# Will this change to a Trainium2 kernel pass its check?

The kernel runs 3 model parts in a row (ditl, mixerb, mamba370) on the 8 cores of one Trainium2 chip. It is written with Tile and Bass and kept as a source tree under src/, which a build step joins into one file. The check builds it, runs it in the instruction-level simulator with the race detector on, and compares the outputs with a reference. The source before the change passes.

## The change

~~~diff
--- a/src/ditl/loads.py
+++ b/src/ditl/loads.py
@@ -7,8 +7,8 @@
     for load in (
         (sb("d.condb"), [(sb("d.condb")[:], ins["ditl_cond"][:, :].rearrange("o (p f) -> (o p) f", f=1))]),
         tile(0),
+        tile(1),
         (sb("d.wmod01"), [(sb("d.wmod01")[:], wmod[:, 0:4])]),
-        tile(1),
         tile(2),
         tile(3),
     ):
@@ -18,10 +18,8 @@
         (rows[0:1, :], ctx.row("ditl_b_q")),
         (rows[1:2, :], ctx.row("ditl_b_k")),
         (rows[2:10, :], ctx.rows("ditl_b_up")),
-    ]), (sb("d.bmodb"), [
-        (sb("d.bmodb")[:, 0:2], ins["ditl_b_mod"][0:2048].rearrange("(v p k) -> p v k", v=2, k=8)),
-        (sb("d.bmodb")[:, 2:4], ins["ditl_b_mod"][3072:5120].rearrange("(v k p) -> p v k", v=2, p=128)),
-    ])])
+        (rows[10:26, :], ins["ditl_b_mod"][3072:5120].rearrange("(o p) -> o p", p=128)),
+    ]), (sb("d.bmodb"), [(sb("d.bmodb")[:], ins["ditl_b_mod"][0:2048].rearrange("(v p k) -> p v k", v=2, k=8))])])
     burst([(sb("d.w" + n), [(sb("d.w" + n)[:], ins["ditl_w_" + n][:, :].rearrange("(p k) f -> p k f", k=8))]) for n in ("q", "k", "v")])
     bmod = ins["ditl_b_mod"][:].rearrange("(o v p) -> o v p", o=1, p=1024)
     burst([
--- a/src/ditl/mod.py
+++ b/src/ditl/mod.py
@@ -15,10 +15,11 @@
     return ctx.exchange.gather(
         ctx.sb("d.modg")[0:8, 2048 * c : 2048 * c + 2048], ctx.sb("d.modrow")[0:128:32, c, :], "R g f -> S R (g f)")
 def bias(ctx):
-    nc, raw, cols = ctx.nc, ctx.sb("d.bmodb"), ctx.sb("d.bmodc")
-    for v in range(2):
-        nc.vector.tensor_copy(cols[:, 2 * v], raw[:, 2 * v])
-        nc.vector.tensor_single_scalar(cols[:, 2 * v + 1], raw[:, 2 * v + 1], 1.0, OP.add)
+    nc, cols, vec = ctx.nc, ctx.sb("d.bmodc"), ctx.sb("d.vec.cols")
+    nc.vector.tensor_copy(cols[:, 0], ctx.sb("d.bmodb")[:, 0])
+    nc.vector.tensor_single_scalar(cols[:, 1], ctx.sb("d.bmodb")[:, 1], 1.0, OP.add)
+    nc.gpsimd.tensor_copy(cols[:, 2], vec[:, 10:18])
+    nc.gpsimd.tensor_single_scalar(cols[:, 3], vec[:, 18:26], 1.0, OP.add)
 def columns(ctx, bank, dst, second):
     nc, sb = ctx.nc, ctx.sb
     b = ctx.bank(bank, (P, 2, 8), F32, "modc")
--- a/src/ditl/plan.py
+++ b/src/ditl/plan.py
@@ -3,7 +3,7 @@
 from src.common.types import BF16, F32, P
 def regions():
     r = Region
-    return vectors.regions("d.vec", 10, "start", "d.norm", "d.ffn") + [
+    return vectors.regions("d.vec", 26, "start", "d.norm", "d.ffn") + [
         *(r(f"d.in{m}", (P, 1024), BF16, "start", "d.norm") for m in range(4)),
         r("d.condb", (P, 1), BF16, "start", "start"),
         r("d.cond", (P, 2), F32, "start", "start"),
@@ -13,7 +13,7 @@
         r("d.modrow", (P, 3, 512), BF16, "start", "d.attn"),
         r("d.modg", (8, 6144), BF16, "start", "d.ffn"),
         r("d.bmod", (1, 2, 1024), BF16, "start", "d.ffn"),
-        r("d.bmodb", (P, 4, 8), BF16, "start", "d.norm"),
+        r("d.bmodb", (P, 2, 8), BF16, "start", "d.norm"),
         r("d.bmodc", (P, 4, 8), F32, "d.norm", "d.attn"),
         r("d.mod01", (P, 16), F32, "d.norm", "d.norm"),
         r("d.mod34", (P, 16), F32, "d.attn", "d.proj"),
--- a/src/ditl/scores.py
+++ b/src/ditl/scores.py
@@ -10,10 +10,7 @@
         warm.fill(ctx, fill)
         nmax = sb("d.nmax")[:, 4 * h + m : 4 * h + m + 1]
         nc.vector.tensor_reduce(nmax, bank[:], AX.X, OP.max, negate=True)
-        if h == 0:
-            nc.scalar.activation(sb("d.dmax")[:, h, m], sb("c.ident")[:], ACT.Copy, scale=nmax)
-        else:
-            nc.gpsimd.tensor_single_scalar(sb("d.dmax")[:, h, m], sb("c.ident")[:], nmax, OP.mult)
+        nc.gpsimd.tensor_single_scalar(sb("d.dmax")[:, h, m], sb("c.ident")[:], nmax, OP.mult)
 def exponentials(ctx, h):
     nc, sb = ctx.nc, ctx.sb
     for n in range(4):
--- a/src/mamba370/loads.py
+++ b/src/mamba370/loads.py
@@ -11,8 +11,10 @@
         pieces.append((rows[8 + 4 * f : 12 + 4 * f, :], taps[:, 2048 + 128 * f : 2176 + 128 * f]))
     cols = [(sb("s.hcolb")[0:P:32, i : i + 1], ins["mamba370_" + n][:].rearrange("(p o) -> p o", o=1)) for i, n in enumerate(("dt_bias", "a_log"))]
     return [(rows, pieces), (sb("s.skip4"), [(sb("s.skip4")[:], ctx.row("mamba370_skip"))]), (sb("s.hcolb"), cols)]
+def out(ctx):
+    ctx.stream.burst([(ctx.sb("s.wo"), [(ctx.sb("s.wo")[:], ctx.tiles(ctx.ins["mamba370_w_o"][:, :]))])])
 def weights(ctx, hold=None):
-    ins, sb, w = ctx.ins, ctx.sb, ctx.sb("s.w")
+    ins, w = ctx.ins, ctx.sb("s.w")
     pid = ctx.stream.pid(ctx.nc.sync)
     ctx.stream.burst([
         (w, [
@@ -21,6 +23,5 @@
             (w[:, :, PUT:GATE], ctx.tiles(ins["mamba370_w_u"][:, 2048:2304])),
             (w[:, :, GATE:DT], ctx.tiles(ins["mamba370_w_z"][:, :])),
         ]),
-        (sb("s.wo"), [(sb("s.wo")[:], ctx.tiles(ins["mamba370_w_o"][:, :]))]),
     ], hold=hold)
 
--- a/src/mamba370/plan.py
+++ b/src/mamba370/plan.py
@@ -6,11 +6,11 @@
     r = Region
     return vectors.regions("s.vec", 26, EARLY, "d.out", "s.proj") + [
         r("s.w", (P, 8, 776), BF16, SINCE, "s.scan"),
-        r("s.wo", (P, 2, 1024), BF16, SINCE, "s.out"),
-        r("s.skip4", (1, 4), BF16, EARLY, "d.out"),
-        r("s.skiprow", (1, 256), BF16, EARLY, "d.out"),
+        r("s.wo", (P, 2, 1024), BF16, "d.ffn", "s.out"),
+        r("s.skip4", (1, 4), BF16, EARLY, "m.tok0"),
+        r("s.skiprow", (1, 256), BF16, EARLY, "m.tok0"),
         r("s.skip", (P, 2), F32, EARLY, "s.scan"),
-        r("s.hcolb", (P, 2), BF16, EARLY, "d.out"),
+        r("s.hcolb", (P, 2), BF16, EARLY, "m.tok0"),
         r("s.hcol", (P, 4), F32, EARLY, "s.scan"),
         r("s.wdt", (P, 8, P), BF16, EARLY, "s.scan"),
         r("s.diag", (P, 16, P), BF16, EARLY, "s.scan"),
--- a/src/mamba370/prep.py
+++ b/src/mamba370/prep.py
@@ -1,4 +1,3 @@
-from src.common import vectors
 from src.common.types import ACT, F32, OP, P
 from src.mamba370.config import DT
 def weights(ctx):
@@ -10,28 +9,29 @@
         nc.vector.tensor_tensor(w[:, k, 0 : DT + 4], w[:, k, 0 : DT + 4], w[:, 6 + k, 0 : DT + 4], OP.add)
         nc.vector.tensor_single_scalar(wo[:, k], wo[:, k], vec[:, 24 + k : 25 + k], OP.mult)
     nc.vector.tensor_copy(sb("s.wdt")[:, :, 0:P:32], w[:, :, DT : DT + 4])
+def constants(ctx):
+    nc, sb, neg = ctx.nc, ctx.sb, ctx.sb("s.neg")
+    nc.gpsimd.memset(sb("s.hcolb")[:], 0.0)
+    nc.gpsimd.memset(neg[:], 0.0)
+    nc.gpsimd.affine_select(out=neg[:], in_=neg[:], pattern=[[1, P]], compare_op=OP.is_ge, fill=-1e30, base=0, channel_multiplier=-1)
+    nc.gpsimd.memset(sb("s.minus")[:], -1.0)
+    nc.gpsimd.memset(sb("s.onesf")[:], 1.0)
+    nc.gpsimd.memset(sb("s.u")[:, :, 0:4], 0.0)
+    nc.gpsimd.memset(sb("s.wdt")[:], 0.0)
 def taps(ctx):
     nc, sb = ctx.nc, ctx.sb
     for i in range(16):
         nc.gpsimd.tensor_scalar(sb("s.diag")[:, i], sb("c.ident")[:], sb("s.vec.cols")[:, i : i + 1], 0.5, OP.mult, OP.mult)
-    nc.gpsimd.memset(sb("s.u")[:, :, 0:4], 0.0)
-    nc.gpsimd.memset(sb("s.wdt")[:], 0.0)
-def heads(ctx, bank):
+def heads(ctx):
     nc, sb = ctx.nc, ctx.sb
-    vectors.columns(ctx, "s.vec", bank)
-    neg, hcol, skip = sb("s.neg"), sb("s.hcol"), sb("s.skiprow")
-    nc.gpsimd.memset(neg[:], 0.0)
-    nc.gpsimd.affine_select(out=neg[:], in_=neg[:], pattern=[[1, P]], compare_op=OP.is_ge, fill=-1e30, base=0, channel_multiplier=-1)
+    nc.scalar.activation(sb("s.hcol")[:, 2:3], sb("s.hcolb")[:, 1:2], ACT.Exp)
+    nc.vector.tensor_copy(sb("s.hcol")[:, 0:1], sb("s.hcolb")[:, 0:1])
     nc.vector.tensor_copy(sb("s.eye")[:], sb("c.ident")[:, 0:P:32])
-    nc.vector.memset(sb("s.minus")[:], -1.0)
-    nc.vector.memset(sb("s.onesf")[:], 1.0)
-    nc.vector.memset(hcol[:], 0.0)
-    for h in range(4):
-        nc.vector.tensor_copy(hcol[32 * h : 32 * h + 1, 0:2], sb("s.hcolb")[32 * h : 32 * h + 1, :])
-    nc.scalar.activation(hcol[:, 2:3], hcol[:, 1:2], ACT.Exp)
-    nc.vector.tensor_copy(skip[:].rearrange("p (h e) -> p h e", e=64), sb("s.skip4")[:].unsqueeze(2).to_broadcast([1, 4, 64]))
+def skip(ctx, bank):
+    nc, sb, row = ctx.nc, ctx.sb, ctx.sb("s.skiprow")
+    nc.vector.tensor_copy(row[:].rearrange("p (h e) -> p h e", e=64), sb("s.skip4")[:].unsqueeze(2).to_broadcast([1, 4, 64]))
     b = ctx.bank(bank, (P, 2), F32, "skip")
     for f in range(2):
-        nc.tensor.matmul(b[:, f : f + 1], skip[:, 128 * f : 128 * f + 128], sb("c.ones")[0:1, 0:1], start=True, stop=True)
+        nc.tensor.matmul(b[:, f : f + 1], row[:, 128 * f : 128 * f + 128], sb("c.ones")[0:1, 0:1], start=True, stop=True)
     nc.vector.tensor_copy(sb("s.skip")[:], b[:])
 
--- a/src/mamba370/proj.py
+++ b/src/mamba370/proj.py
@@ -1,6 +1,6 @@
 from src.common.types import ACT, F32, OP, P
 from src.mamba370.config import GATE
-U_BANKS, CONV_BANKS, Z_BANK = {2: 1, 3: 2, 0: 3, 1: 1}, {2: 4, 3: 5, 0: 4, 1: 5}, 6
+U_BANKS, CONV_BANKS, Z_BANK = {2: 1, 3: 2, 0: 3, 1: 4}, {2: 5, 3: 6, 0: 4, 1: 5}, 6
 def moving(ctx, k):
     return ctx.sb("s.nG")[:, :, k, :].rearrange("p r (a i) -> p a r i", a=2)
 def multiply(ctx, out, weights):
--- a/src/mamba370/scan.py
+++ b/src/mamba370/scan.py
@@ -1,5 +1,5 @@
 from src.common.types import ACT, BF16, F32, OP, P
-RUN_BANKS, LINK_BANK, V_BANK, MIX_BANKS = (0, 1, 2, 3), 4, 5, (6, 4)
+RUN_BANKS, LINK_BANK, V_BANK, MIX_BANKS = (0, 1, 2, 3), 4, 5, (4, 5)
 def exponents(ctx):
     nc, sb = ctx.nc, ctx.sb
     run, neg, minus = sb("s.runT"), sb("s.neg"), sb("s.minus")
--- a/src/mamba370/steps.py
+++ b/src/mamba370/steps.py
@@ -1,10 +1,10 @@
 from src.common.types import ACT, F32, OP, P
 from src.mamba370.proj import multiply
-BANK = 0
+DT_BANK, COL_BANK = 0, 6
 def start(ctx):
     nc, sb = ctx.nc, ctx.sb
     t, hcol = sb("s.tmp"), sb("s.hcol")
-    bank = ctx.bank(BANK, (P, 256), F32, "dt")
+    bank = ctx.bank(DT_BANK, (P, 256), F32, "dt")
     multiply(ctx, bank[:], sb("s.wdt"))
     nc.scalar.activation(t[:, 0], bank[:], ACT.Abs, bias=hcol[:, 0:1])
     nc.scalar.activation(t[:, 1], t[:, 0], ACT.Exp, scale=-1.0)
@@ -18,7 +18,7 @@
     nc.vector.tensor_tensor_scan(sb("s.runT")[:], sb("s.onesf")[:], t[:, 0], 0.0, OP.mult, OP.add)
 def columns(ctx):
     nc, sb = ctx.nc, ctx.sb
-    bank = ctx.bank(BANK, (P, 2, 8), F32, "col")
+    bank = ctx.bank(COL_BANK, (P, 2, 8), F32, "col")
     for a in range(2):
         for i, src in enumerate((sb("s.dtT"), sb("s.runT"))):
             nc.tensor.matmul(bank[:, a, 4 * i : 4 * i + 4], src[:, 128 * a : 128 * a + 128], sb("s.eye")[:], start=True, stop=True)
--- a/src/mixerb/plan.py
+++ b/src/mixerb/plan.py
@@ -2,8 +2,8 @@
 from src.common.arena import Region
 from src.common.types import BF16, F32, P
 from src.mixerb.config import BLOCKS, COLS
-SMALL, SINCE = "start", "d.ffn"
-DOWN_SINCE = {0: "d.ffn", 1: "d.ffn"}
+SMALL = "start"
+UP_SINCE, DOWN_SINCE = {0: "start", 1: "d.ffn"}, {0: "d.proj", 1: "d.ffn"}
 def regions():
     r = Region
     out = [
@@ -16,14 +16,14 @@
         out += [
             r(f"m.g{n}", (P, COLS), BF16, SMALL, tok),
             r(f"m.b{n}", (P, COLS), BF16, SMALL, tok),
-            r(f"m.wtu{n}", (P, 2, 384), BF16, SINCE, tok),
-            r(f"m.wtd{n}", (P, 3, P), BF16, SINCE, tok),
+            r(f"m.wtu{n}", (P, 2, 384), BF16, UP_SINCE[n], tok),
+            r(f"m.wtd{n}", (P, 3, P), BF16, UP_SINCE[n], tok),
             r(f"m.btd{n}", (1, P), BF16, SMALL, tok),
-            r(f"m.wup{n}", (P, 6, 768), BF16, SINCE, ch),
+            r(f"m.wup{n}", (P, 6, 768), BF16, UP_SINCE[n], ch),
             r(f"m.wdn{n}", (P, 6, 768), BF16, DOWN_SINCE[n], ch),
             r(f"m.bdn{n}", (1, 768), BF16, SMALL, ch),
             r(f"m.bc{n}", (P, 6), BF16, SMALL, "m.tok0"),
-            r(f"m.bup{n}", (P, 6), F32, SINCE, ch),
+            r(f"m.bup{n}", (P, 6), F32, "d.ffn", ch),
             r(f"m.st{n}", (P, 2, 6), F32, tok, ch),
             r(f"m.mv{n}", (P, 4), F32, tok, tok),
             r(f"m.mw{n}", (P, 4), F32, tok, ch),
--- a/src/schedule.py
+++ b/src/schedule.py
@@ -27,6 +27,7 @@
     ditl_loads.first(ctx)
     nc.scalar.preload_act_table(ACT.Exp)
     consts.build(ctx)
+    mamba_prep.constants(ctx)
     fold.build(ctx)
     mod.silu(ctx)
     ex.open([sb("d.modg")])
@@ -35,7 +36,8 @@
     ditl_loads.proj(ctx)
     ditl_loads.up(ctx)
     ctx.stream.burst(mamba_loads.small(ctx) + mixer_loads.small(ctx, 0) + mixer_loads.small(ctx, 1))
-    warm.fill(ctx, 16)
+    mixer_loads.up(ctx, 0)
+    warm.fill(ctx, 14)
     norm_in.stats(ctx)
     norm_in.normalize(ctx)
     vectors.columns(ctx, "d.vec", 2)
@@ -43,10 +45,14 @@
     mod.columns(ctx, 1, sb("d.mod01"), 0)
     warm.fill(ctx, 4)
     project = qkv.Project(ctx)
+    ex.open([sb("d.modg")])
     for k in range(8):
         norm_in.transpose(ctx, k)
         if k > 2:
             project.add(k - 3)
+    mod.partial(ctx, 1, 3, nc.scalar.copy)
+    mod.partial(ctx, 2, 4, nc.scalar.copy)
+    ex.arrive(mod.gather(ctx, 1) + mod.gather(ctx, 2), [sb("d.modg")])
     for k in range(5, 8):
         project.add(k)
     project.finish()
@@ -55,11 +61,7 @@
     warm.fill(ctx, 3)
     scores.maxima(ctx, 0, 0)
     scores.maxima(ctx, 1, 0)
-    ex.open([sb("d.modg")])
     scores.exponentials(ctx, 0)
-    mod.partial(ctx, 1, 5, nc.vector.tensor_copy)
-    mod.partial(ctx, 2, 6, nc.vector.tensor_copy)
-    ex.arrive(mod.gather(ctx, 1) + mod.gather(ctx, 2), [sb("d.modg")])
     scores.exponentials(ctx, 1)
     attend.values(ctx, 0)
     ex.open([sb("d.mixG")])
@@ -70,30 +72,32 @@
     mod.state_rows(ctx, 5, sb("d.mod2"))
     mod.columns(ctx, 6, sb("d.mod34"), 1)
     proj.own_rows(ctx, 3)
-    warm.fill(ctx, 5, sb("d.mixT")[:])
+    warm.fill(ctx, 3, sb("d.mixT")[:])
 def ditl_feed_forward(ctx):
     nc, sb, ex = ctx.nc, ctx.sb, ctx.exchange
     ditl_loads.down(ctx, proj.project(ctx))
+    mixer_loads.down(ctx, 0)
     norm_mid.normalize(ctx)
     ex.open([sb("d.h2G")])
     warm.fill(ctx, 4)
     norm_mid.send(ctx)
     warm.fill(ctx, 1, sb("d.n2S")[:, 7].rearrange("p k t -> p (k t)"))
     mod.all_rows(ctx, (3, 4), sb("d.mod5"))
-    mamba_prep.heads(ctx, 6)
+    vectors.columns(ctx, "s.vec", 6)
+    mamba_prep.heads(ctx)
     nc.scalar.preload_act_table(ACT.Gelu_apprx_tanh)
-    warm.fill(ctx, 8)
+    warm.fill(ctx, 5)
     begun = up.up(ctx)
     ditl_out.fold(ctx)
     mamba_prep.taps(ctx)
-    mixer_loads.up(ctx, 0, begun)
-    mixer_loads.down(ctx, 0)
-    mixer_loads.up(ctx, 1)
+    mixer_loads.up(ctx, 1, begun)
+    mixer_loads.down(ctx, 1)
+    mamba_loads.out(ctx)
     ex.open([sb("d.partG")])
     down.down(ctx)
     mixer_prep.turn(ctx, 0, 6)
     mixer_prep.fold(ctx, 0, 6)
-    warm.fill(ctx, 4)
+    warm.fill(ctx, 3)
     ex.open([sb("m.xG0"), sb("m.hG0"), sb("d.y0G")], sems=3)
     ditl_out.finish(ctx)
 def mixer(ctx):
@@ -110,15 +114,15 @@
             ex.arrive(ditl_out.send(ctx, 2), [sb("d.y0G")], sem=2)
             mixer_prep.turn(ctx, 1, 4)
             mixer_prep.fold(ctx, 1, 4)
+            mamba_prep.skip(ctx, 4)
         else:
             mamba_prep.weights(ctx)
-        warm.fill(ctx, 11, h[:])
+        warm.fill(ctx, 5, h[:])
         begun = token.up(ctx, n)
         banks = token.down(ctx, n)
         channel.normalize(ctx, n, banks)
         if n == 0:
-            mixer_loads.down(ctx, 1, begun)
-            mamba_loads.weights(ctx)
+            mamba_loads.weights(ctx, begun)
         else:
             ditl_out.store(ctx)
         warm.fill(ctx, 8)
@@ -141,33 +145,34 @@
     ex.arrive(mamba_norm.send(ctx, 0), [sb("s.nG")], block=True)
     channel.fold_rows(ctx, 1, 2)
     ex.arrive(mixer_out.send(ctx, 1), [sb("m.y1G")], sem=1)
-    warm.fill(ctx, 13, sb("s.nT")[:].rearrange("p k t -> p (k t)"))
+    warm.fill(ctx, 6, sb("s.nT")[:].rearrange("p k t -> p (k t)"))
     steps.start(ctx)
     nc.scalar.preload_act_table(ACT.Exp)
     mamba_proj.features(ctx, 2)
     mamba_proj.features(ctx, 3)
+    mamba_proj.conv(ctx, 2)
     steps.run(ctx)
     mamba_proj.features(ctx, 0)
-    mamba_proj.conv(ctx, 2)
     mamba_proj.conv(ctx, 3)
     mamba_proj.features(ctx, 1)
+    exponents = scan.exponents(ctx)
+    steps.columns(ctx)
     mamba_proj.conv(ctx, 0)
-    steps.columns(ctx)
-    exponents = scan.exponents(ctx)
+    scan.fade(ctx, 0, exponents)
     mamba_proj.conv(ctx, 1)
-    scan.fade(ctx, 0, exponents)
+    scan.link(ctx)
     scan.fade(ctx, 1, exponents)
-    scan.link(ctx)
-    mamba_proj.gate(ctx, 0)
     scan.scaled_values(ctx)
     scan.weigh(ctx, 0)
+    mamba_proj.gate(ctx, 0)
     scan.weigh(ctx, 1)
     scan.fade(ctx, 2, exponents)
-    scan.fade(ctx, 3, exponents)
     scan.mix(ctx, 0)
     mamba_proj.gate(ctx, 1)
+    scan.fade(ctx, 3, exponents)
     scan.weigh(ctx, 2)
     scan.weigh(ctx, 3)
+    warm.fill(ctx, 4)
     scan.mix(ctx, 1)
     mixer_out.store(ctx)
     ex.open([sb("s.partG0"), sb("s.partG1")], sems=2)
~~~

## Review

The diff moves loads, banks and exchange openings in src/schedule.py. Which calls stand between the moved lines?

~~~text
$ cat -n src/schedule.py | sed -n '14,93p'
14	        sbuf, psum = arena.open_pools(stack, tc)
15	        last = STAGES[-1]
16	        regions = consts.regions(last) + fold.regions(last) + ditl_plan.regions() + mixer_plan.regions() + mamba_plan.regions()
17	        ctx = Ctx(tc, ins, outs, arena.Arena(sbuf, psum, regions, STAGES))
18	        stack.enter_context(tc.manual_schedule(engines={ENG.PE, ENG.Activation, ENG.DVE, ENG.Pool, ENG.SP}))
19	        ditl_start(ctx)
20	        ditl_attention(ctx)
21	        ditl_feed_forward(ctx)
22	        mamba(ctx, mixer(ctx))
23	        ctx.exchange.close()
24	def ditl_start(ctx):
25	    nc, sb, ex = ctx.nc, ctx.sb, ctx.exchange
26	    ctx.stream.pid(nc.vector)
27	    ditl_loads.first(ctx)
28	    nc.scalar.preload_act_table(ACT.Exp)
29	    consts.build(ctx)
30	    fold.build(ctx)
31	    mod.silu(ctx)
32	    ex.open([sb("d.modg")])
33	    mod.partial(ctx, 0, 0, nc.scalar.copy)
34	    ex.arrive(mod.gather(ctx, 0), [sb("d.modg")])
35	    ditl_loads.proj(ctx)
36	    ditl_loads.up(ctx)
37	    ctx.stream.burst(mamba_loads.small(ctx) + mixer_loads.small(ctx, 0) + mixer_loads.small(ctx, 1))
38	    warm.fill(ctx, 16)
39	    norm_in.stats(ctx)
40	    norm_in.normalize(ctx)
41	    vectors.columns(ctx, "d.vec", 2)
42	    mod.bias(ctx)
43	    mod.columns(ctx, 1, sb("d.mod01"), 0)
44	    warm.fill(ctx, 4)
45	    project = qkv.Project(ctx)
46	    for k in range(8):
47	        norm_in.transpose(ctx, k)
48	        if k > 2:
49	            project.add(k - 3)
50	    for k in range(5, 8):
51	        project.add(k)
52	    project.finish()
53	def ditl_attention(ctx):
54	    nc, sb, ex = ctx.nc, ctx.sb, ctx.exchange
55	    warm.fill(ctx, 3)
56	    scores.maxima(ctx, 0, 0)
57	    scores.maxima(ctx, 1, 0)
58	    ex.open([sb("d.modg")])
59	    scores.exponentials(ctx, 0)
60	    mod.partial(ctx, 1, 5, nc.vector.tensor_copy)
61	    mod.partial(ctx, 2, 6, nc.vector.tensor_copy)
62	    ex.arrive(mod.gather(ctx, 1) + mod.gather(ctx, 2), [sb("d.modg")])
63	    scores.exponentials(ctx, 1)
64	    attend.values(ctx, 0)
65	    ex.open([sb("d.mixG")])
66	    attend.values(ctx, 1)
67	    attend.turn(ctx)
68	    attend.send(ctx)
69	    mixer_prep.select(ctx)
70	    mod.state_rows(ctx, 5, sb("d.mod2"))
71	    mod.columns(ctx, 6, sb("d.mod34"), 1)
72	    proj.own_rows(ctx, 3)
73	    warm.fill(ctx, 5, sb("d.mixT")[:])
74	def ditl_feed_forward(ctx):
75	    nc, sb, ex = ctx.nc, ctx.sb, ctx.exchange
76	    ditl_loads.down(ctx, proj.project(ctx))
77	    norm_mid.normalize(ctx)
78	    ex.open([sb("d.h2G")])
79	    warm.fill(ctx, 4)
80	    norm_mid.send(ctx)
81	    warm.fill(ctx, 1, sb("d.n2S")[:, 7].rearrange("p k t -> p (k t)"))
82	    mod.all_rows(ctx, (3, 4), sb("d.mod5"))
83	    mamba_prep.heads(ctx, 6)
84	    nc.scalar.preload_act_table(ACT.Gelu_apprx_tanh)
85	    warm.fill(ctx, 8)
86	    begun = up.up(ctx)
87	    ditl_out.fold(ctx)
88	    mamba_prep.taps(ctx)
89	    mixer_loads.up(ctx, 0, begun)
90	    mixer_loads.down(ctx, 0)
91	    mixer_loads.up(ctx, 1)
92	    ex.open([sb("d.partG")])
93	    down.down(ctx)
~~~

The lines showed the orders of ditl_start and ditl_attention, but not the phase borders of the plans. The hunks in steps.py split BANK = 0 into DT_BANK and COL_BANK = 6. Which engines read the dt bank, and what does columns read and write once it follows scan.exponents?

~~~text
$ cat -n src/mamba370/steps.py | sed -n '1,30p'
1	from src.common.types import ACT, F32, OP, P
2	from src.mamba370.proj import multiply
3	BANK = 0
4	def start(ctx):
5	    nc, sb = ctx.nc, ctx.sb
6	    t, hcol = sb("s.tmp"), sb("s.hcol")
7	    bank = ctx.bank(BANK, (P, 256), F32, "dt")
8	    multiply(ctx, bank[:], sb("s.wdt"))
9	    nc.scalar.activation(t[:, 0], bank[:], ACT.Abs, bias=hcol[:, 0:1])
10	    nc.scalar.activation(t[:, 1], t[:, 0], ACT.Exp, scale=-1.0)
11	    nc.scalar.activation(t[:, 2], t[:, 1], ACT.Ln, bias=1.0)
12	    nc.vector.tensor_scalar(t[:, 3], bank[:], hcol[:, 0:1], 0.0, OP.add, OP.max)
13	def run(ctx):
14	    nc, sb = ctx.nc, ctx.sb
15	    dt, t = sb("s.dtT"), sb("s.tmp")
16	    nc.vector.tensor_tensor(dt[:], t[:, 3], t[:, 2], OP.add)
17	    nc.vector.tensor_single_scalar(t[:, 0], dt[:], sb("s.hcol")[:, 2:3], OP.mult)
18	    nc.vector.tensor_tensor_scan(sb("s.runT")[:], sb("s.onesf")[:], t[:, 0], 0.0, OP.mult, OP.add)
19	def columns(ctx):
20	    nc, sb = ctx.nc, ctx.sb
21	    bank = ctx.bank(BANK, (P, 2, 8), F32, "col")
22	    for a in range(2):
23	        for i, src in enumerate((sb("s.dtT"), sb("s.runT"))):
24	            nc.tensor.matmul(bank[:, a, 4 * i : 4 * i + 4], src[:, 128 * a : 128 * a + 128], sb("s.eye")[:], start=True, stop=True)
25	    nc.vector.tensor_copy(sb("s.col")[:], bank[:])
~~~

The diff changes MIX_BANKS in src/mamba370/scan.py to (4, 5), and moves exponents, fade and link in the schedule. Which bank does each of these claim, and which engine reads it before the next claimant?

~~~text
$ cat -n src/mamba370/scan.py | sed -n '1,75p'
1	from src.common.types import ACT, BF16, F32, OP, P
2	RUN_BANKS, LINK_BANK, V_BANK, MIX_BANKS = (0, 1, 2, 3), 4, 5, (6, 4)
3	def exponents(ctx):
4	    nc, sb = ctx.nc, ctx.sb
5	    run, neg, minus = sb("s.runT"), sb("s.neg"), sb("s.minus")
6	    banks = [ctx.bank(b, (P, 384), F32, "runb") for b in RUN_BANKS]
7	    for at, src, masked in ((slice(0, 256), slice(0, 256), slice(0, 128)), (slice(256, 384), slice(128, 256), slice(256, 384))):
8	        for h, bank in enumerate(banks):
9	            row = slice(32 * h, 32 * h + 1)
10	            nc.tensor.matmul(bank[:, at], minus[row, :], run[row, src], start=True, stop=False)
11	        for bank in banks:
12	            nc.tensor.matmul(bank[:, masked], sb("c.ident")[:], neg[:], start=False, stop=True)
13	    return banks
14	def fade(ctx, h, banks):
15	    for a, at in ((0, slice(0, 256)), (1, slice(256, 384))):
16	        ctx.nc.scalar.activation(ctx.sb("s.fade")[:, h, at], banks[h][:, at], ACT.Exp, bias=ctx.sb("s.col")[:, a, 4 + h : 5 + h])
17	def link(ctx):
18	    nc, sb = ctx.nc, ctx.sb
19	    put, get = sb("s.uT")[:, 2], sb("s.uT")[:, 3]
20	    bank = ctx.bank(LINK_BANK, (P, 384), F32, "link")
21	    nc.tensor.matmul(bank[:, 0:256], put[:, 0:128], get, start=True, stop=True)
22	    nc.tensor.matmul(bank[:, 256:384], put[:, 128:256], get[:, 128:256], start=True, stop=True)
23	    nc.vector.tensor_copy(sb("s.link")[:], bank[:])
24	def scaled_values(ctx):
25	    nc, sb = ctx.nc, ctx.sb
26	    bank = ctx.bank(V_BANK, (P, 2, 256), BF16, "vT")
27	    for a in range(2):
28	        for f in range(2):
29	            nc.tensor.transpose(bank[:, a, 128 * f : 128 * f + 128], sb("s.uT")[:, f, 128 * a : 128 * a + 128], sb("c.ident")[:])
30	    split = lambda ap: ap.rearrange("p t (h e) -> p t h e", e=64)
31	    nc.vector.tensor_tensor(split(sb("s.vd")[:]), split(bank[:]), sb("s.col")[:, :, 0:4].unsqueeze(3).to_broadcast([P, 2, 4, 64]), OP.mult)
32	def weigh(ctx, h):
33	    fade = ctx.sb("s.fade")[:, h]
34	    ctx.nc.vector.tensor_tensor(fade, fade, ctx.sb("s.link")[:], OP.mult)
35	def mix(ctx, f):
36	    nc, sb = ctx.nc, ctx.sb
37	    fades, vd = sb("s.fade"), sb("s.vd")
38	    bank = ctx.bank(MIX_BANKS[f], (P, 256), F32, "mix")
39	    for q in range(2):
40	        h, e = 2 * f + q, slice(64 * q, 64 * q + 64)
41	        src = slice(64 * h, 64 * h + 64)
42	        nc.tensor.matmul(bank[e, :], vd[:, 0, src], fades[:, h, 0:256], start=True, stop=False)
43	        nc.tensor.matmul(bank[e, 128:256], vd[:, 1, src], fades[:, h, 256:384], start=False, stop=True)
44	    nc.vector.scalar_tensor_tensor(sb("s.mix")[:, f], sb("s.uT")[:, f], sb("s.skip")[:, f : f + 1], bank[:], OP.mult, OP.add)
45	    nc.vector.scalar_tensor_tensor(sb("s.gm")[:, f], sb("s.gate")[:, f], 0.5, sb("s.mix")[:, f], OP.mult, OP.mult)
46	    nc.scalar.activation(sb("s.gm2")[:, f], sb("s.gm")[:, f], ACT.Square)
~~~

The dt bank is read by scalar and vector; columns is fed by s.dtT and s.runT and feeds s.col, which fade needs. The scan banks are now 0 to 3, 4, 5, 4, 5. From the proj.py hunk: which engines read the banks of features, conv and gate, and which tiles do they need?

~~~text
$ cat -n src/mamba370/proj.py | sed -n '1,60p'
1	from src.common.types import ACT, F32, OP, P
2	from src.mamba370.config import GATE
3	U_BANKS, CONV_BANKS, Z_BANK = {2: 1, 3: 2, 0: 3, 1: 1}, {2: 4, 3: 5, 0: 4, 1: 5}, 6
4	def moving(ctx, k):
5	    return ctx.sb("s.nG")[:, :, k, :].rearrange("p r (a i) -> p a r i", a=2)
6	def multiply(ctx, out, weights):
7	    for k in range(6):
8	        ctx.nc.tensor.matmul(out, weights[:, k], moving(ctx, k), start=k == 0, stop=k == 5)
9	def features(ctx, f):
10	    bank = ctx.bank(U_BANKS[f], (P, 256), F32, "u")
11	    multiply(ctx, bank[:], ctx.sb("s.w")[:, :, 128 * f : 128 * f + 128])
12	    ctx.nc.vector.tensor_copy(ctx.sb("s.u")[:, f, 4:260], bank[:])
13	def conv(ctx, f):
14	    nc, u, th = ctx.nc, ctx.sb("s.u"), ctx.sb("s.th")
15	    bank = ctx.bank(CONV_BANKS[f], (P, 256), F32, "conv")
16	    for j in range(4):
17	        nc.tensor.matmul(bank[:], ctx.sb("s.diag")[:, 4 * f + j], u[:, f, 1 + j : 257 + j], start=j == 0, stop=j == 3)
18	    nc.scalar.activation(th[:, f], bank[:], ACT.Tanh)
19	    nc.vector.scalar_tensor_tensor(ctx.sb("s.uT")[:, f], th[:, f], 1.0, bank[:], OP.add, OP.mult)
20	def gate(ctx, f):
21	    nc, th = ctx.nc, ctx.sb("s.th")
22	    bank = ctx.bank(Z_BANK, (P, 256), F32, "z")
23	    multiply(ctx, bank[:], ctx.sb("s.w")[:, :, GATE + 128 * f : GATE + 128 * f + 128])
24	    nc.scalar.activation(th[:, 4 + f], bank[:], ACT.Tanh, scale=0.5)
25	    nc.vector.scalar_tensor_tensor(ctx.sb("s.gate")[:, f], th[:, 4 + f], 1.0, bank[:], OP.add, OP.mult)
~~~

From ctx.arena in src/schedule.py line 17 and the Region import of the plans: how is each region placed, do its stages bound who shares its bytes, and what happens when the regions do not fit?

~~~text
$ cat -n src/common/arena.py | sed -n '1,75p'
1	from src.common.types import F32, P, PSUM, size_of
2	LIMIT = 207 * 1024
3	BANK = 2048
4	class Region:
5	    def __init__(self, name, shape, dtype, first, last):
6	        self.name, self.shape, self.dtype, self.first, self.last = name, list(shape), dtype, first, last
7	        n = size_of(dtype)
8	        for d in shape[1:]:
9	            n *= d
10	        self.bytes = (n + 63) // 64 * 64
11	        self.offset = None
12	def pack(regions, stages):
13	    index = {s: i for i, s in enumerate(stages)}
14	    placed, top = [], 0
15	    for r in sorted(regions, key=lambda r: -r.bytes):
16	        a, b = index[r.first], index[r.last]
17	        assert a <= b, r.name
18	        busy = sorted((q.offset, q.offset + q.bytes) for q in placed if index[q.first] <= b and a <= index[q.last])
19	        at = 0
20	        for lo, hi in busy:
21	            if at + r.bytes <= lo:
22	                break
23	            at = max(at, hi)
24	        r.offset = at
25	        placed.append(r)
26	        top = max(top, at + r.bytes)
27	    assert top <= LIMIT, f"the plan needs {top} bytes of SBUF"
28	    return top
29	class Arena:
30	    def __init__(self, sbuf, psum, regions, stages):
31	        self.sbuf, self.psum = sbuf, psum
32	        self.used = pack(regions, stages)
33	        self.regions = {r.name: r for r in regions}
34	        assert len(self.regions) == len(regions), "two regions with one name"
35	        self.tiles, self.count = {}, 0
36	    def __getitem__(self, name):
37	        if name not in self.tiles:
38	            r = self.regions[name]
39	            self.tiles[name] = self.sbuf.tile(r.shape, r.dtype, name=name.replace(".", "_"), tag=name, offset=r.offset)
40	        return self.tiles[name]
41	    def bank(self, index, shape=(P, 512), dtype=F32, name="bank"):
42	        self.count += 1
43	        tag = f"{name}{self.count}"
44	        return self.psum.tile(list(shape), dtype, name=tag, tag=tag, offset=index * BANK)
45	def open_pools(stack, tc):
46	    sbuf = stack.enter_context(tc.tile_pool(name="arena", bufs=1))
47	    psum = stack.enter_context(tc.tile_pool(name="banks", bufs=1, space=PSUM))
48	    return sbuf, psum
~~~

Arena packs by stage overlap with a limit of 207 KiB, and bank tiles sit at index times 2048. The hazards are these: early memsets in prep.constants on tiles whose stage starts later, skip4 outliving its region, packing over the limit, banks in mamba, and moved exchanges. From which stages do the tiles of prep.constants live?

~~~text
$ cat -n src/mamba370/plan.py | sed -n '1,55p'
1	from src.common import vectors
2	from src.common.arena import Region
3	from src.common.types import BF16, F32, P
4	EARLY, SINCE = "start", "m.tok0"
5	def regions():
6	    r = Region
7	    return vectors.regions("s.vec", 26, EARLY, "d.out", "s.proj") + [
8	        r("s.w", (P, 8, 776), BF16, SINCE, "s.scan"),
9	        r("s.wo", (P, 2, 1024), BF16, SINCE, "s.out"),
10	        r("s.skip4", (1, 4), BF16, EARLY, "d.out"),
11	        r("s.skiprow", (1, 256), BF16, EARLY, "d.out"),
12	        r("s.skip", (P, 2), F32, EARLY, "s.scan"),
13	        r("s.hcolb", (P, 2), BF16, EARLY, "d.out"),
14	        r("s.hcol", (P, 4), F32, EARLY, "s.scan"),
15	        r("s.wdt", (P, 8, P), BF16, EARLY, "s.scan"),
16	        r("s.diag", (P, 16, P), BF16, EARLY, "s.scan"),
17	        r("s.neg", (P, P), BF16, EARLY, "s.scan"),
18	        r("s.eye", (P, 4), F32, EARLY, "s.scan"),
19	        r("s.minus", (P, P), F32, EARLY, "s.scan"),
20	        r("s.onesf", (P, 256), F32, EARLY, "s.scan"),
21	        r("s.st", (P, 8), F32, "s.proj", "s.out"),
22	        r("s.sq", (P, 512), F32, "s.proj", "s.scan"),
23	        r("s.n", (P, 384), BF16, "s.proj", "s.scan"),
24	        r("s.nT", (P, 6, 32), BF16, "s.proj", "s.scan"),
25	        r("s.nG", (P, 8, 6, 32), BF16, "start", "s.scan"),
26	        r("s.u", (P, 4, 260), BF16, EARLY, "s.scan"),
27	        r("s.th", (P, 6, 256), BF16, "s.proj", "s.scan"),
28	        r("s.uT", (P, 4, 256), BF16, "s.proj", "s.scan"),
29	        r("s.gate", (P, 2, 256), BF16, "s.proj", "s.scan"),
30	        r("s.dtT", (P, 256), F32, "s.proj", "s.scan"),
31	        r("s.tmp", (P, 4, 256), F32, "s.proj", "s.scan"),
32	        r("s.runT", (P, 256), F32, "s.proj", "s.scan"),
33	        r("s.col", (P, 2, 8), F32, "s.proj", "s.scan"),
34	        r("s.link", (P, 384), BF16, "s.scan", "s.scan"),
35	        r("s.fade", (P, 4, 384), BF16, "s.scan", "s.scan"),
36	        r("s.vd", (P, 2, 256), BF16, "s.scan", "s.scan"),
37	        r("s.mix", (P, 2, 256), F32, "s.scan", "s.scan"),
38	        r("s.gm", (P, 2, 256), BF16, "s.scan", "s.out"),
39	        r("s.gm2", (P, 2, 256), BF16, "s.scan", "s.out"),
40	        r("s.part", (P, 2056), BF16, "s.out", "s.out"),
41	        r("s.partG0", (P, 1032), BF16, "start", "s.out"),
42	        r("s.partG1", (P, 1024), BF16, "start", "s.out"),
43	        r("s.y2", (P, 512), BF16, "s.out", "s.out"),
44	        r("s.y2G", (P, 2, 1024), BF16, "start", "s.out"),
45	    ]
~~~

All tiles of prep.constants live from EARLY = start, which closes their early memsets as to placement. SINCE for s.w is m.tok0. Which DiT tiles live in start and d.norm, where m.wup0 is now added, and which end before d.proj and free bytes for m.wdn0?

~~~text
$ cat -n src/ditl/plan.py | sed -n '1,70p'
1	from src.common import vectors
2	from src.common.arena import Region
3	from src.common.types import BF16, F32, P
4	def regions():
5	    r = Region
6	    return vectors.regions("d.vec", 10, "start", "d.norm", "d.ffn") + [
7	        *(r(f"d.in{m}", (P, 1024), BF16, "start", "d.norm") for m in range(4)),
8	        r("d.condb", (P, 1), BF16, "start", "start"),
9	        r("d.cond", (P, 2), F32, "start", "start"),
10	        r("d.sc", (P, 32), BF16, "start", "d.attn"),
11	        r("d.wmod01", (P, 4, 512), BF16, "start", "start"),
12	        r("d.wmod25", (P, 8, 512), BF16, "start", "d.attn"),
13	        r("d.modrow", (P, 3, 512), BF16, "start", "d.attn"),
14	        r("d.modg", (8, 6144), BF16, "start", "d.ffn"),
15	        r("d.bmod", (1, 2, 1024), BF16, "start", "d.ffn"),
16	        r("d.bmodb", (P, 4, 8), BF16, "start", "d.norm"),
17	        r("d.bmodc", (P, 4, 8), F32, "d.norm", "d.attn"),
18	        r("d.mod01", (P, 16), F32, "d.norm", "d.norm"),
19	        r("d.mod34", (P, 16), F32, "d.attn", "d.proj"),
20	        r("d.mod2", (P, 512), F32, "d.attn", "d.proj"),
21	        r("d.mod5", (P, 1024), BF16, "d.attn", "d.ffn"),
22	        r("d.bv", (1, P), BF16, "start", "d.qkv"),
23	        r("d.bo", (1, 1024), BF16, "start", "d.proj"),
24	        r("d.bdn", (1, 1024), BF16, "start", "d.out"),
25	        r("d.wq", (P, 8, P), BF16, "start", "d.qkv"),
26	        r("d.wk", (P, 8, P), BF16, "start", "d.qkv"),
27	        r("d.wv", (P, 8, P), BF16, "start", "d.qkv"),
28	        r("d.wo", (P, 8, 1024), BF16, "start", "d.proj"),
29	        r("d.wup", (P, 8, 1024), BF16, "start", "d.ffn"),
30	        r("d.wdn", (P, 8, 1024), BF16, "start", "d.ffn"),
31	        r("d.st", (P, 4, 2, 6), F32, "start", "d.norm"),
32	        r("d.mv", (P, 4, 2), F32, "start", "d.norm"),
33	        r("d.rs", (P, 2, 4), F32, "start", "d.norm"),
34	        r("d.hT", (P, 8, 512), BF16, "d.norm", "d.qkv"),
35	        r("d.qT", (P, 2, 512), BF16, "start", "d.attn"),
36	        r("d.kT", (P, 512), BF16, "d.qkv", "d.attn"),
37	        r("d.v", (P, 4, 2, 65), BF16, "d.qkv", "d.attn"),
38	        r("d.nmax", (P, 8), F32, "d.attn", "d.attn"),
39	        r("d.dmax", (P, 2, 4, P), BF16, "d.attn", "d.attn"),
40	        r("d.pT", (P, 8, 512), BF16, "d.attn", "d.attn"),
41	        r("d.recip", (P, 2, 4), F32, "d.attn", "d.attn"),
42	        r("d.mixn", (P, 4, P), BF16, "d.attn", "d.attn"),
43	        r("d.mixT", (P, 512), BF16, "d.attn", "d.attn"),
44	        r("d.mixG", (P, 8, 64), BF16, "start", "d.proj"),
45	        r("d.rows", (64, 1024), BF16, "start", "d.attn"),
46	        r("d.xown", (P, 512), F32, "d.attn", "d.proj"),
47	        r("d.x1", (P, 512), F32, "d.proj", "d.out"),
48	        r("d.st2", (P, 2, 6), F32, "d.proj", "d.proj"),
49	        r("d.mv2", (P, 4), F32, "d.proj", "d.proj"),
50	        r("d.n2", (P, 512), BF16, "d.proj", "d.proj"),
51	        r("d.n2T", (P, 8, 64), BF16, "d.proj", "d.proj"),
52	        r("d.n2S", (P, 8, 8, 32), BF16, "d.proj", "d.ffn"),
53	        r("d.h2G", (P, 8, 8, 32), BF16, "start", "d.ffn"),
54	        r("d.hid", (P, 8, 256), BF16, "d.ffn", "d.ffn"),
55	        r("d.part", (P, 2, 1024), BF16, "d.ffn", "d.out"),
56	        r("d.partG", (P, 2, 1024), BF16, "start", "d.out"),
57	        r("d.y0", (P, 512), BF16, "d.out", "m.tok0"),
58	        r("d.y0G", (P, 4, 2, 512), BF16, "start", "m.ch0"),
59	    ]
~~~

From the schedule hunks: does mamba_prep.skip at bank 4 stand in stage m.tok0, and which bank claims and exchange openings follow up to the last mix?

~~~text
$ cat -n src/schedule.py | sed -n '93,172p'
93	    down.down(ctx)
94	    mixer_prep.turn(ctx, 0, 6)
95	    mixer_prep.fold(ctx, 0, 6)
96	    warm.fill(ctx, 4)
97	    ex.open([sb("m.xG0"), sb("m.hG0"), sb("d.y0G")], sems=3)
98	    ditl_out.finish(ctx)
99	def mixer(ctx):
100	    nc, sb, ex = ctx.nc, ctx.sb, ctx.exchange
101	    x = xb = sb("d.y0")
102	    for n in range(2):
103	        hG, xG, h = sb(f"m.hG{n}"), sb(f"m.xG{n}"), sb(f"m.h{n}")
104	        gather.normalize(ctx, n, x)
105	        warm.fill(ctx, 6)
106	        got = gather.rows(ctx, hG, h), gather.rows(ctx, xG, xb, sem=1)
107	        ex.arrive(got[0], [hG], block=n == 0)
108	        ex.arrive(got[1], [xG], sem=1)
109	        if n == 0:
110	            ex.arrive(ditl_out.send(ctx, 2), [sb("d.y0G")], sem=2)
111	            mixer_prep.turn(ctx, 1, 4)
112	            mixer_prep.fold(ctx, 1, 4)
113	        else:
114	            mamba_prep.weights(ctx)
115	        warm.fill(ctx, 11, h[:])
116	        begun = token.up(ctx, n)
117	        banks = token.down(ctx, n)
118	        channel.normalize(ctx, n, banks)
119	        if n == 0:
120	            mixer_loads.down(ctx, 1, begun)
121	            mamba_loads.weights(ctx)
122	        else:
123	            ditl_out.store(ctx)
124	        warm.fill(ctx, 8)
125	        ex.open([sb(f"m.partG{n}")])
126	        channel.up(ctx, n)
127	        channel.quarter(ctx, n, banks)
128	        channel.down(ctx, n)
129	        if n:
130	            nc.scalar.preload_act_table_set("natural_log_exp_and_others")
131	        warm.fill(ctx, 9, sb(f"m.part{n}")[:, 1])
132	        ex.open([sb("m.xG1"), sb("m.hG1")] if n == 0 else [sb("s.nG"), sb("m.y1G")], sems=2)
133	        x = channel.fold(ctx, n)
134	        if n == 0:
135	            xb = sb("m.xb")
136	            nc.scalar.copy(xb[:], x[:, 0:384])
137	    return x
138	def mamba(ctx, x):
139	    nc, sb, ex = ctx.nc, ctx.sb, ctx.exchange
140	    mamba_norm.normalize(ctx, x)
141	    ex.arrive(mamba_norm.send(ctx, 0), [sb("s.nG")], block=True)
142	    channel.fold_rows(ctx, 1, 2)
143	    ex.arrive(mixer_out.send(ctx, 1), [sb("m.y1G")], sem=1)
144	    warm.fill(ctx, 13, sb("s.nT")[:].rearrange("p k t -> p (k t)"))
145	    steps.start(ctx)
146	    nc.scalar.preload_act_table(ACT.Exp)
147	    mamba_proj.features(ctx, 2)
148	    mamba_proj.features(ctx, 3)
149	    steps.run(ctx)
150	    mamba_proj.features(ctx, 0)
151	    mamba_proj.conv(ctx, 2)
152	    mamba_proj.conv(ctx, 3)
153	    mamba_proj.features(ctx, 1)
154	    mamba_proj.conv(ctx, 0)
155	    steps.columns(ctx)
156	    exponents = scan.exponents(ctx)
157	    mamba_proj.conv(ctx, 1)
158	    scan.fade(ctx, 0, exponents)
159	    scan.fade(ctx, 1, exponents)
160	    scan.link(ctx)
161	    mamba_proj.gate(ctx, 0)
162	    scan.scaled_values(ctx)
163	    scan.weigh(ctx, 0)
164	    scan.weigh(ctx, 1)
165	    scan.fade(ctx, 2, exponents)
166	    scan.fade(ctx, 3, exponents)
167	    scan.mix(ctx, 0)
168	    mamba_proj.gate(ctx, 1)
169	    scan.weigh(ctx, 2)
170	    scan.weigh(ctx, 3)
171	    scan.mix(ctx, 1)
172	    mixer_out.store(ctx)
~~~

The lines put skip in the n = 0 branch before token.up, and modg is open from before the loop in ditl_start. Later bank claims in mamba follow each previous reader of that bank. What do open and arrive in the exchange call?

~~~text
$ grep -rnE 'sem|def |wait|clear|nc\.|engine' src/common/exchange.py
4:    def __init__(self, tc):
6:    def open(self, outs, sems=1):
8:        self.block = self.tc.collective(replica_groups=GROUP, shared_outs=[o[:] for o in outs], sems=sems)
10:    def close(self):
14:    def gather(self, dst, src, pattern, sem=0, **sizes):
15:        return self.cc.remote_dma_broadcast_einops(dst, src, remote_sem=self.cc.sems[sem], repeat=pattern, sizes=sizes or None)
16:    def scatter(self, dst, src, pattern, sem=0, **sizes):
17:        return self.cc.remote_dma_broadcast_einops(dst, src, remote_sem=self.cc.sems[sem], rearrange=pattern, sizes=sizes or None)
18:    def arrive(self, count, outs, sem=0, block=False):
19:        return self.cc.wait_inc(self.cc.sems[sem], count, acquire=[o[:] for o in outs], block_collective=block)
~~~

Each open builds a collective over its shared outputs, and the order modg, modg, mixG stays; the library holds the engine waits, not these lines. The diff claims banks 3 and 4 in mod.partial while qkv.Project is unfinished. Which banks do the DiT modules and warm claim, and where?

~~~text
$ grep -rnE '\.bank\(|BANKS? *=|BANKS?,.*=|def bank' src
src/ditl/down.py:1:BANKS = (4, 5, 6, 0)
src/ditl/down.py:7:            bank, at = ctx.bank(BANKS[2 * a + c], name="down"), slice(512 * c, 512 * c + 512)
src/ditl/proj.py:4:    b, rows = ctx.bank(bank, name="own"), sb("d.rows")[:].rearrange("t (b j n) -> t j b n", j=2, n=128)
src/ditl/proj.py:14:        bank, b = ctx.bank(1 + c, name="o"), slice(2 * c, 2 * c + 2)
src/ditl/norm_in.py:25:    bank = ctx.bank(3 + k % 4, (P, 512), BF16, "xT")
src/ditl/mod.py:9:    b = ctx.bank(bank, name="modp")
src/ditl/mod.py:24:    b = ctx.bank(bank, (P, 2, 8), F32, "modc")
src/ditl/mod.py:33:    b = ctx.bank(bank, name="modr")
src/ditl/mod.py:43:        b, at = ctx.bank(bank, name="modr"), slice(512 * c, 512 * c + 512)
src/ditl/norm_mid.py:11:        bank = ctx.bank(4 + half, (P, 2, P), BF16, "n2T")
src/ditl/up.py:2:BANKS = (0, 1, 2, 3)
src/ditl/up.py:7:        bank = ctx.bank(BANKS[f % 4], name="up")
src/ditl/scores.py:3:S_BANKS = ((3, 4, 5, 6), (0, 1, 2, 3))
src/ditl/scores.py:4:T_BANKS = ((4, 5, 6, 0), (1, 2, 3, 4))
src/ditl/scores.py:8:        bank = ctx.bank(S_BANKS[h][m], name="s")
src/ditl/scores.py:20:        bank = ctx.bank(T_BANKS[h][n], name="sT")
src/ditl/attend.py:4:    av, recip = ctx.bank(5 + h, (P, 4, 65), F32, "av"), sb("d.recip")[:, h]
src/ditl/attend.py:12:    bank = ctx.bank(0, (P, 4, P), BF16, "mixT")
src/ditl/qkv.py:5:        self.q, self.k, self.v = ctx.bank(0, name="q"), ctx.bank(1, name="k"), ctx.bank(2, (P, 4, P), F32, "v")
src/ditl/out.py:9:    bank = ctx.bank(1, name="ff")
src/mixerb/channel.py:4:HT_BANK, UP_BANKS, DOWN_BANKS, FOLD_BANK = 4, (0, 1, 2, 3), (4, 0), 1
src/mixerb/channel.py:16:    bank = ctx.bank(HT_BANK, (P, 6, P), BF16, "hT")
src/mixerb/channel.py:23:        bank = ctx.bank(UP_BANKS[f % 4], (P, P), name="up")
src/mixerb/channel.py:36:        bank = ctx.bank(DOWN_BANKS[j], name="dn")
src/mixerb/channel.py:44:    bank = ctx.bank(FOLD_BANK, name="xx")
src/mixerb/channel.py:49:    out, cols = ctx.bank(bank, name="xr"), ctx.sb(f"m.partG{n}")[:].rearrange("p j (b n) -> p b j n", n=128)
src/mixerb/token.py:3:U_BANKS, X_BANKS = (0, 1, 2, 3, 4, 0), (5, 6)
src/mixerb/token.py:9:        bank = ctx.bank(U_BANKS[i], name="tu")
src/mixerb/token.py:17:    banks = [ctx.bank(b, name="x") for b in X_BANKS]
src/mixerb/prep.py:17:    b = ctx.bank(bank, (P, 6), F32, "bup")
src/common/norm.py:8:    both = ctx.bank(bank, (P, 4), F32, "join")
src/common/warm.py:1:BANK = 7
src/common/warm.py:5:    bank, ones = ctx.bank(BANK, name="warm"), ctx.sb("c.ones")
src/common/arena.py:3:BANK = 2048
src/common/arena.py:41:    def bank(self, index, shape=(P, 512), dtype=F32, name="bank"):
src/common/vectors.py:8:    b = ctx.bank(bank, (P, n), BF16, "vec")
src/common/context.py:9:    def bank(self, *args, **kwargs):
src/common/context.py:10:        return self.arena.bank(*args, **kwargs)
src/mamba370/proj.py:3:U_BANKS, CONV_BANKS, Z_BANK = {2: 1, 3: 2, 0: 3, 1: 1}, {2: 4, 3: 5, 0: 4, 1: 5}, 6
src/mamba370/proj.py:10:    bank = ctx.bank(U_BANKS[f], (P, 256), F32, "u")
(57 lines in all)
~~~

Project holds banks 0, 1 and 2, warm holds 7, and norm_in cycles 3 to 6, so the moved partials on 3 and 4 meet no bank that Project still holds. The memory sum remains open. Which sizes and stages has src/mixerb/plan.py?

~~~text
$ cat -n src/mixerb/plan.py | sed -n '1,50p'
1	from src.common import vectors
2	from src.common.arena import Region
3	from src.common.types import BF16, F32, P
4	from src.mixerb.config import BLOCKS, COLS
5	SMALL, SINCE = "start", "d.ffn"
6	DOWN_SINCE = {0: "d.ffn", 1: "d.ffn"}
7	def regions():
8	    r = Region
9	    out = [
10	        r("m.shift", (P, 3, P), BF16, "start", "s.out"),
11	        r("m.sel", (P, 2, P), BF16, "start", "m.tok1"),
12	    ]
13	    for n in BLOCKS:
14	        tok, ch = f"m.tok{n}", f"m.ch{n}"
15	        out += vectors.regions(f"m.vec{n}", 21, SMALL, "m.tok0", ch)
16	        out += [
17	            r(f"m.g{n}", (P, COLS), BF16, SMALL, tok),
18	            r(f"m.b{n}", (P, COLS), BF16, SMALL, tok),
19	            r(f"m.wtu{n}", (P, 2, 384), BF16, SINCE, tok),
20	            r(f"m.wtd{n}", (P, 3, P), BF16, SINCE, tok),
21	            r(f"m.btd{n}", (1, P), BF16, SMALL, tok),
22	            r(f"m.wup{n}", (P, 6, 768), BF16, SINCE, ch),
23	            r(f"m.wdn{n}", (P, 6, 768), BF16, DOWN_SINCE[n], ch),
24	            r(f"m.bdn{n}", (1, 768), BF16, SMALL, ch),
25	            r(f"m.bc{n}", (P, 6), BF16, SMALL, "m.tok0"),
26	            r(f"m.bup{n}", (P, 6), F32, SINCE, ch),
27	            r(f"m.st{n}", (P, 2, 6), F32, tok, ch),
28	            r(f"m.mv{n}", (P, 4), F32, tok, tok),
29	            r(f"m.mw{n}", (P, 4), F32, tok, ch),
30	            r(f"m.c{n}", (P, COLS), F32, tok, tok),
31	            r(f"m.h{n}", (P, COLS), BF16, tok, tok),
32	            r(f"m.hG{n}", (P, 2, 2, COLS), BF16, "start", tok),
33	            r(f"m.xG{n}", (P, 2, 2, COLS), BF16, "start", tok),
34	            r(f"m.u{n}", (P, 3, 2, COLS), BF16, tok, tok),
35	            r(f"m.h2{n}", (P, 2, COLS), BF16, tok, ch),
36	            r(f"m.hT{n}", (P, 6, P), BF16, ch, ch),
37	            r(f"m.hid{n}", (P, 6, P), BF16, ch, ch),
38	            r(f"m.xq{n}", (P, 2, COLS), F32, ch, ch),
39	            r(f"m.part{n}", (P, 2, COLS), BF16, ch, ch),
40	            r(f"m.partG{n}", (P, 2, COLS), BF16, "start", ch),
41	        ]
42	    return out + [
43	        r("m.xb", (P, COLS), BF16, "m.ch0", "m.tok1"),
44	        r("m.y1", (P, COLS), BF16, "m.ch1", "s.out"),
45	        r("m.y1r", (P, 512), BF16, "m.ch1", "s.out"),
46	        r("m.y1G", (P, 2, 768), BF16, "start", "s.scan"),
47	    ]
~~~

The plan bears m.wtu0, m.wtd0 and m.wup0 from start after the change and m.bup0 still from d.ffn; the known parts leave room below the limit, constants and fold unread. Does mixer_loads.up write a tile that is not yet alive at start, and do up and down take the hold argument?

~~~text
$ cat -n src/mixerb/loads.py | sed -n '1,50p'
1	def one(ctx, name, src):
2	    return ctx.sb(name), [(ctx.sb(name)[:], src)]
3	def small(ctx, n):
4	    ins, sb = ctx.ins, ctx.sb
5	    rows, pieces = sb(f"m.vec{n}.rows"), []
6	    for at, name in ((0, f"b_tu{n}"), (3, f"g_c{n}"), (9, f"b_c{n}"), (15, f"b_c{n}up")):
7	        src = ctx.rows("mixerb_" + name)
8	        pieces.append((rows[at : at + src.shape[0], :], src))
9	    affine = []
10	    for v in ("g", "b"):
11	        src = ins[f"mixerb_{v}_t{n}"][:].rearrange("(b j n) -> j b n", j=2, n=128)
12	        dst = sb(f"m.{v}{n}")[:].rearrange("p (b n) -> p b n", n=128)
13	        affine.append((sb(f"m.{v}{n}"), [(dst[64 * j : 64 * j + 64], src[j].partition_broadcast(64)) for j in range(2)]))
14	    return [
15	        (rows, pieces),
16	        *affine,
17	        one(ctx, f"m.btd{n}", ctx.row(f"mixerb_b_td{n}")),
18	        one(ctx, f"m.bdn{n}", ctx.row(f"mixerb_b_c{n}down")),
19	    ]
20	def up(ctx, n, hold=None):
21	    ins = ctx.ins
22	    ctx.stream.burst([
23	        one(ctx, f"m.wup{n}", ctx.tiles(ins[f"mixerb_w_c{n}up"][:, :])),
24	        one(ctx, f"m.wtu{n}", ctx.tiles(ins[f"mixerb_w_tu{n}"][:, :])),
25	        one(ctx, f"m.wtd{n}", ctx.tiles(ins[f"mixerb_w_td{n}"][:, :])),
26	    ], hold=hold)
27	def down(ctx, n, hold=None):
28	    ctx.stream.burst([one(ctx, f"m.wdn{n}", ctx.tiles(ctx.ins[f"mixerb_w_c{n}down"][:, :]))], hold=hold)
~~~

The load lines answered both parts: up writes m.wup, m.wtu and m.wtd, not m.bup, and up and down both accept hold. Exchange waits in the library, hold in the stream, and the sizes of constants and fold were not read. Does the check accept the changed kernel?

## Verdict

1. The change moves loads, memsets, exchange openings and PSUM banks.
2. Banks: arena.py:41-48 makes a new tile at a fixed offset per claim. In new mamba order, exponents claims 0 to 3 after the scalar and vector reads of the dt bank and after features 2, 3 and 0 are read. Until fade 3 the claims are 6, 4, 5, 4, 5, 6, 4, 6, so no held exponent bank is reclaimed. columns on 6 follows conv 3, link on 4 follows conv 0, and mix on 5 follows vT, each after the earlier reads in program order.
3. s.dtT and s.runT are written in steps.run before exponents and columns, and s.col before fade 0 (steps.py:16-25, scan.py:14-16).
4. Moved partials use banks 3 and 4; Project holds 0 to 2 (qkv.py:5) and warm 7. The collectives keep their order. Library waits were not read, so this is open, weighed as low.
5. prep.constants touches tiles alive from start; skip runs in m.tok0, the new last stage of s.skip4. hcolb is cleared before its load, and Exp reads the whole column.
6. Memory weighs most: the early m.wup0 set and m.wdn0 fit the listed plans with room under 207 KiB; constants and fold were not read.
7. The bias columns 10 to 26 map the same values as the old layout. Likely outcome: it passes.

Forecast: passes.

## The check

~~~text
tile_stack_ditl_mixerb_mamba370.py: 42 modules, 1307 lines
Relative error of output 0 in the simulator: 2.565e-03
Relative error of output 1 in the simulator: 4.797e-03
Relative error of output 2 in the simulator: 6.528e-03
1 passed
~~~

## What the pass rests on

The check passed with three relative errors of at most 6.528e-03. The change puts exponents before steps.columns, so exponent bank 0 is held until fade 0, which also needs s.col. Does the build fail in a cycle when columns goes back to bank 0?

COL_BANK = 6 keeps the col tile away from bank 0, which scan.exponents claims before steps.columns in the new order. fade 0 reads the exponent tile of bank 0 and takes its bias from s.col, which columns copies out of its bank. With COL_BANK = 0 the col tile waits for the release of the exponent tile, the release waits for fade 0, and fade 0 needs s.col, which waits for the col tile. Tile's scheduler should find this cycle at the build and refuse the kernel.

~~~diff
--- a/src/mamba370/steps.py
+++ b/src/mamba370/steps.py
@@ -1,6 +1,6 @@
 from src.common.types import ACT, F32, OP, P
 from src.mamba370.proj import multiply
-DT_BANK, COL_BANK = 0, 6
+DT_BANK, COL_BANK = 0, 0
 def start(ctx):
     nc, sb = ctx.nc, ctx.sb
     t, hcol = sb("s.tmp"), sb("s.hcol")
~~~

A deadlock at the build is likely: Tile's scheduler should report that the col tile waits for the slot of bank 0, held by the runb tile until fade 0. The 8 cores likely never run.

~~~text
tile_stack_ditl_mixerb_mamba370.py: 42 modules, 1307 lines
E   concourse.bass_interp.DeadlockException: Deadlock detected!
E   Tile col135_1650 (needed by I-1651, InstMatmult from src/mamba370/steps.py:24) is waiting for a slot of tag 'col135' (without tag= or offset=, a tile's tag is its name) of pool 'banks' (bufs=1); live tiles on the bytes of that tag's free slots: runb131_1630.
E   If tiles on the same bytes must be live at the same time, give one of them other bytes, for example with offset= or a larger ring window.
Core 0 deadlocked waiting for tile slot col135_1650 (space=PSUM, bytes=262144, tag=Some("col135_banks_98")) in I-1651
(cores stuck: [0]; every core's waits and its program are in check.log)
1 failed
~~~

## Why

In the changed src/schedule.py, scan.exponents claims banks 0 to 3 before steps.columns runs, and scan.fade 0 later reads the bank 0 tile with its bias from s.col, which columns copies out of the col tile. COL_BANK = 6 in src/mamba370/steps.py keeps col off bank 0, and that version passed. With COL_BANK = 0 the build ended in a deadlock: col135 waited for a slot while runb131 was live on those bytes. This isolates the bank choice alone; no run isolated the moved loads, memsets, exchange openings or region stages. In these versions, the col tile on bank 0 held when columns came before exponents, the col tile on bank 6 held when columns came after, and bank 0 with columns between exponents and fade 0 failed.

Read before the verdict: src/schedule.py:14-93, src/mamba370/steps.py:1-30, src/mamba370/scan.py:1-75, src/mamba370/proj.py:1-60, src/common/arena.py:1-75, src/mamba370/plan.py:1-55, src/ditl/plan.py:1-70, src/schedule.py:93-172, src/mixerb/plan.py:1-50, src/mixerb/loads.py:1-50.
